# Will this change to a Trainium2 kernel pass its check?

The kernel runs 3 model parts in a row (gptneo, yuan, nllbd) on the 8 cores of one Trainium2 chip. It is written with Tile and Bass and kept as a source tree under src/, which a build step joins into one file. The check builds it, runs it in the instruction-level simulator with the race detector on, and compares the outputs with a reference. The source before the change passes.

## The change

~~~diff
--- a/src/nllbd/residual.py
+++ b/src/nllbd/residual.py
@@ -9,7 +9,7 @@
     pe, act, dve = nc.tensor, nc.scalar, nc.vector
     acc, load, at = mem["n_y"], (W_O, W_CO)[i], first(WIDTHS, ("nllbd_b_o", "nllbd_b_co")[i])
     pe.wait_ge(sem["n_xc"], 2 * i)
-    pe.wait_ge(sem["n_meme"], 5)
+    pe.wait_ge(sem["n_meme"], 4 + i)
     products.row(core, acc, mem["brow"][0:1, at : at + 128])
     pe.wait_ge(sem["n_x"], i)
     products.add(core, acc, [mem["y1_own"][:, 0:128]] if i == 0 else [mem["n_x_bf"], mem["n_x_lo"]])
--- a/src/nllbd/sources.py
+++ b/src/nllbd/sources.py
@@ -27,6 +27,7 @@
     pe, act, mem, sem = core.nc.tensor, core.nc.scalar, core.mem, core.sem
     pe.wait_ge(sem[RING_NAMES[W_CV % RING]], 16 * (W_CV // RING + 1))
     pe.wait_ge(sem["n_meme"], 4)
+    pe.wait_ge(sem["n_xc"], 2)
     at = first(WIDTHS, "nllbd_b_cv")
     for c in range(3):
         for r in range(8):
--- a/src/schedule.py
+++ b/src/schedule.py
@@ -42,15 +42,13 @@
     scores.new(core)
     rotary.expand(core, 1)
     softmax.run(core, 0)
-    scores.cached(core, 1, range(16))
+    scores.cached(core, 1, range(32))
     softmax.new_value(core, 0)
-    sources.flip(core)
-    scores.cached(core, 1, range(16, 32))
-    sources.keys(core)
-    sources.values(core)
     values.run(core, 0, range(2))
     softmax.run(core, 1)
     values.close(core, 0)
+    sources.flip(core)
+    sources.keys(core)
     softmax.new_value(core, 1)
     values.run(core, 1, range(4))
     values.close(core, 1)
@@ -75,7 +73,8 @@
     norms.send(core, 1, mem["n_x"], mem["n_x_bf"])
     residual.keep(core, 0)
     stream.issue(core, core.nc.scalar, nllbd.late(core, "c"), nllbd.W_CO)
-    warm.run(core, 8, "n_pt0", w)
+    sources.values(core)
+    warm.run(core, 2, "n_pt0", w)
     norms.project(core, 1)
     output.send(core)
     queries.run(core, 1)
~~~

## Review

In what order are the phases issued around the three changed places in lines 1 to 80 of src/schedule.py, and which calls stand between the moved ones?

~~~text
$ cat -n src/schedule.py | sed -n '1,80p'
1	from src.common import consts, exchange, stream, vectors, warm
2	from src.gptneo import down, norm, reduce, up
3	from src.gptneo import plan as gptneo
4	from src.nllbd import attend, ffn, prepare, queries, residual, sources
5	from src.nllbd import norm as norms
6	from src.nllbd import plan as nllbd
7	from src.nllbd import reduce as total
8	from src.yuan import keys, output, project, rotary, scores, softmax, values
9	from src.yuan import plan as yuan
10	SEMS = consts.NAMES + stream.RING_NAMES + vectors.NAMES + gptneo.SEMS + yuan.SEMS + nllbd.SEMS
11	REMOTE = nllbd.REMOTE
12	SLOTS = exchange.SLOTS + gptneo.SLOTS + yuan.SLOTS + nllbd.SLOTS
13	def run(core):
14	    gptneo.load_input(core)
15	    vectors.load(core)
16	    yuan.load_gain(core)
17	    mem, sync = core.mem, core.nc.sync
18	    stream.issue(core, sync, gptneo.stream(core), gptneo.UP)
19	    stream.issue(core, sync, yuan.stream(core, sync.partition_id(), nllbd.sources(core), nllbd.projections(core)), gptneo.END)
20	    consts.build(core)
21	    norm.run(core)
22	    pid = core.nc.gpsimd.partition_id()
23	    gptneo.own_input(core, pid)
24	    vectors.own_gains(core, pid)
25	    consts.build_late(core)
26	    up.run(core)
27	    vectors.spread_turns(core)
28	    down.run(core)
29	    reduce.send_parts(core)
30	    keys.transpose(core, range(0, 8))
31	    reduce.run(core)
32	    output.residual(core, pid)
33	    keys.transpose(core, range(8, 16))
34	    warm.run(core, 16, "y_sc0", mem["y_k0"][:, 0, :])
35	    project.run(core)
36	    rotary.turn(core)
37	    rotary.flip(core)
38	    prepare.columns(core)
39	    for n in range(16, 32):
40	        scores.cached(core, 0, [2 * n - 32, 2 * n - 31])
41	        keys.transpose(core, [n])
42	    scores.new(core)
43	    rotary.expand(core, 1)
44	    softmax.run(core, 0)
45	    scores.cached(core, 1, range(16))
46	    softmax.new_value(core, 0)
47	    sources.flip(core)
48	    scores.cached(core, 1, range(16, 32))
49	    sources.keys(core)
50	    sources.values(core)
51	    values.run(core, 0, range(2))
52	    softmax.run(core, 1)
53	    values.close(core, 0)
54	    softmax.new_value(core, 1)
55	    values.run(core, 1, range(4))
56	    values.close(core, 1)
57	    values.send(core)
58	    prepare.rows(core, 0)
59	    warm.run(core, 5, "warm", core.mem["y_v1"][:, 0, :])
60	    output.run(core, 0)
61	    norms.send(core, 0, core.mem["y1_own"][:, 0:128], core.mem["y1_own"][:, 0:128])
62	def decode(core):
63	    mem = core.mem
64	    w = mem["n_w_qkv"].rearrange("p r n -> p (r n)")[:, 0:512]
65	    stream.issue(core, core.nc.scalar, nllbd.late(core, "a"), nllbd.W_O)
66	    warm.run(core, 8, "n_rowp", w)
67	    norms.project(core, 0)
68	    total.clear(core)
69	    queries.run(core, 0)
70	    attend.run(core, 0)
71	    prepare.rows(core, 1)
72	    output.run(core, 1)
73	    warm.run(core, 2, "n_pt0", w)
74	    residual.add(core, 0)
75	    norms.send(core, 1, mem["n_x"], mem["n_x_bf"])
76	    residual.keep(core, 0)
77	    stream.issue(core, core.nc.scalar, nllbd.late(core, "c"), nllbd.W_CO)
78	    warm.run(core, 8, "n_pt0", w)
79	    norms.project(core, 1)
80	    output.send(core)
~~~

The printed lines show the old order: flip, second score half, keys, values, then values.run at 47 to 51. What do flip, keys and values of sources.py wait on, write and increment?

~~~text
$ cat -n src/nllbd/sources.py | sed -n '1,60p'
1	from src.common.stream import RING, RING_NAMES
2	from src.common.vectors import WIDTHS, first
3	from src.nllbd.plan import MEM, W_CK, W_CV
4	def flip(core):
5	    pe, act, mem, sem = core.nc.tensor, core.nc.scalar, core.mem, core.sem
6	    pe.wait_ge(sem[RING_NAMES[MEM % RING]], 16 * (MEM // RING + 1))
7	    pe.wait_ge(sem["y_kta"], 11)
8	    pe.wait_ge(sem["y_ktv"], 21)
9	    act.wait_ge(sem["y_sc"], 32)
10	    for c in range(3):
11	        for r in range(8):
12	            x = pe.transpose(mem[f"n_memp{c}"][:, r, :], mem["n_mem"][:, c, r::8], mem["ident"])
13	        x.then_inc(sem["n_mem"], 1)
14	        act.wait_ge(sem["n_mem"], c + 1)
15	        act.copy(mem["n_memT"][:, :, c, :], mem[f"n_memp{c}"]).then_inc(sem["n_meme"], 1)
16	def keys(core):
17	    pe, act, mem, sem = core.nc.tensor, core.nc.scalar, core.mem, core.sem
18	    pe.wait_ge(sem[RING_NAMES[W_CK % RING]], 16 * (W_CK // RING + 1))
19	    pe.wait_ge(sem["n_meme"], 3)
20	    for r in range(8):
21	        pe.matmul(mem["n_memk"], mem["n_w_ck"][:, r, :], mem["n_memT"][:, r].rearrange("p c t -> p (c t)"), start=r == 0, stop=False)
22	    at = first(WIDTHS, "nllbd_b_ck")
23	    pe.matmul(mem["n_memk"], mem["brow"][0:1, at : at + 128], mem["ones"][0:1, 0:1].to_broadcast([1, 384]), start=False, stop=True).then_inc(sem["n_mem"], 1)
24	    act.wait_ge(sem["n_mem"], 4)
25	    act.copy(mem["n_ckT"], mem["n_memk"]).then_inc(sem["n_meme"], 1)
26	def values(core):
27	    pe, act, mem, sem = core.nc.tensor, core.nc.scalar, core.mem, core.sem
28	    pe.wait_ge(sem[RING_NAMES[W_CV % RING]], 16 * (W_CV // RING + 1))
29	    pe.wait_ge(sem["n_meme"], 4)
30	    at = first(WIDTHS, "nllbd_b_cv")
31	    for c in range(3):
32	        for r in range(8):
33	            pe.matmul(mem["n_memv"][:, c, :], mem["n_memT"][:, r, c, :], mem["n_w_cv"][:, r, :], start=c == 0 and r == 0, stop=False, skip_group_check=True)
34	        x = pe.matmul(mem["n_memv"][:, c, :], mem["ones"][0:1, :], mem["brow"][0:1, at : at + 128], start=False, stop=True, skip_group_check=True)
35	    x.then_inc(sem["n_mem"], 1)
36	    act.wait_ge(sem["n_mem"], 5)
37	    act.copy(mem["n_cv"], mem["n_memv"]).then_inc(sem["n_meme"], 1)
~~~

The diff alters the n_meme count in residual.py from 5 to 4 + i. What do the functions of residual.py wait on, write and increment?

~~~text
$ cat -n src/nllbd/residual.py | sed -n '1,60p'
1	from src.common import products
2	from src.common.exchange import ARRIVED
3	from src.common.stream import RING, RING_NAMES
4	from src.common.types import ALU
5	from src.common.vectors import WIDTHS, first
6	from src.nllbd.plan import W_CO, W_O
7	def add(core, i):
8	    nc, mem, sem = core.nc, core.mem, core.sem
9	    pe, act, dve = nc.tensor, nc.scalar, nc.vector
10	    acc, load, at = mem["n_y"], (W_O, W_CO)[i], first(WIDTHS, ("nllbd_b_o", "nllbd_b_co")[i])
11	    pe.wait_ge(sem["n_xc"], 2 * i)
12	    pe.wait_ge(sem["n_meme"], 5)
13	    products.row(core, acc, mem["brow"][0:1, at : at + 128])
14	    pe.wait_ge(sem["n_x"], i)
15	    products.add(core, acc, [mem["y1_own"][:, 0:128]] if i == 0 else [mem["n_x_bf"], mem["n_x_lo"]])
16	    pe.wait_ge(sem[RING_NAMES[load % RING]], 16 * (load // RING + 1))
17	    pe.wait_ge(sem[("n_mix_a", "n_mix_c")[i]], ARRIVED)
18	    w = mem[("n_w_o", "n_w_co")[i]]
19	    products.chain(core, acc, [(mem["n_mixes"][:, r, :], w[:, r, :]) for r in range(8)], start=False).then_inc(sem["n_xs"], 1)
20	    act.wait_ge(sem["n_xs"], i + 1)
21	    act.copy(mem["n_x_bf"], acc).then_inc(sem["n_xc"], 1)
22	    dve.wait_ge(sem["n_xc"], 2 * i + 1)
23	    dve.tensor_copy(mem["n_x"], acc).then_inc(sem["n_xc"], 1)
24	def keep(core, i):
25	    dve, mem, sem = core.nc.vector, core.mem, core.sem
26	    dve.wait_ge(sem["n_xc"], 2 * i + 2)
27	    dve.tensor_tensor(mem["n_x_lo"], mem["n_x"], mem["n_x_bf"], ALU.subtract).then_inc(sem["n_x"], 1)
~~~

Lines 11 and 12 of residual.py and lines 28, 29 and 36 of sources.py gave waits of add and values; the late loads of set c are issued just before the moved values. Where in src/ are the tiles of the sources, the late weights and the accumulators placed and read?

~~~text
$ grep -rnE 'n_memv|n_memk|n_memp|n_memT|n_mem"|n_cv|n_ckT|n_w_cv|n_w_ck|n_w_co|n_w_down|n_w_o|n_w_up|"n_y"' src
src/nllbd/norm.py:29:    w, rows = mem[("n_w_qkv", "n_w_cq", "n_w_up")[i]], mem["n_rows"][:, :, COL[site] : COL[site] + WIDTH[site]]
src/nllbd/reduce.py:8:    acc, at = mem["n_y"], first(WIDTHS, "nllbd_b_down")
src/nllbd/sources.py:12:            x = pe.transpose(mem[f"n_memp{c}"][:, r, :], mem["n_mem"][:, c, r::8], mem["ident"])
src/nllbd/sources.py:13:        x.then_inc(sem["n_mem"], 1)
src/nllbd/sources.py:14:        act.wait_ge(sem["n_mem"], c + 1)
src/nllbd/sources.py:15:        act.copy(mem["n_memT"][:, :, c, :], mem[f"n_memp{c}"]).then_inc(sem["n_meme"], 1)
src/nllbd/sources.py:21:        pe.matmul(mem["n_memk"], mem["n_w_ck"][:, r, :], mem["n_memT"][:, r].rearrange("p c t -> p (c t)"), start=r == 0, stop=False)
src/nllbd/sources.py:23:    pe.matmul(mem["n_memk"], mem["brow"][0:1, at : at + 128], mem["ones"][0:1, 0:1].to_broadcast([1, 384]), start=False, stop=True).then_inc(sem["n_mem"], 1)
src/nllbd/sources.py:24:    act.wait_ge(sem["n_mem"], 4)
src/nllbd/sources.py:25:    act.copy(mem["n_ckT"], mem["n_memk"]).then_inc(sem["n_meme"], 1)
src/nllbd/sources.py:33:            pe.matmul(mem["n_memv"][:, c, :], mem["n_memT"][:, r, c, :], mem["n_w_cv"][:, r, :], start=c == 0 and r == 0, stop=False, skip_group_check=True)
src/nllbd/sources.py:34:        x = pe.matmul(mem["n_memv"][:, c, :], mem["ones"][0:1, :], mem["brow"][0:1, at : at + 128], start=False, stop=True, skip_group_check=True)
src/nllbd/sources.py:35:    x.then_inc(sem["n_mem"], 1)
src/nllbd/sources.py:36:    act.wait_ge(sem["n_mem"], 5)
src/nllbd/sources.py:37:    act.copy(mem["n_cv"], mem["n_memv"]).then_inc(sem["n_meme"], 1)
src/nllbd/plan.py:4:SEMS = ["n_gb", "n_rows", "n_rowa", "n_rowv", "n_mem", "n_meme", "n_pay", "n_payt", "n_paye", "n_stat", "n_u", "n_post"]
src/nllbd/plan.py:16:    return [(core.mem["n_mem"], core.ins["nllbd_mem"][:, :].rearrange("(c p) d -> p c d", p=128), [("y_qkv", 2)]), *w]
src/nllbd/ffn.py:22:            x = pe.matmul(mem[f"n_dn{n}"], mem["n_hidT"][:, m, :], mem["n_w_down"][:, m, 512 * n : 512 * n + 512], start=m == 0, stop=m == 3)
src/nllbd/prepare.py:16:    w, ps, cols = mem[("n_w_qkv", "n_w_cq", "n_w_up")[i]], mem["n_rowp"][:, : WIDTH[site]], slice(COL[site], COL[site] + WIDTH[site])
src/nllbd/attend.py:8:    n, kT, small = 128 * BLOCKS[i], mem[("n_kT", "n_ckT")[i]], mem["small"]
src/nllbd/attend.py:9:    value = (lambda c: mem["n_out"][:, 256:384]) if i == 0 else (lambda c: mem["n_cv"][:, c, :])
src/nllbd/residual.py:10:    acc, load, at = mem["n_y"], (W_O, W_CO)[i], first(WIDTHS, ("nllbd_b_o", "nllbd_b_co")[i])
src/nllbd/residual.py:18:    w = mem[("n_w_o", "n_w_co")[i]]
src/common/arena.py:17:    "n_w_up": (R4, (8, 512), BF),
src/common/arena.py:18:    "n_w_down": (R4 + 8 * KB, (4, 1024), BF),
src/common/arena.py:19:    "n_memT": (R4 + 22 * KB, (8, 3, 128), BF),
src/common/arena.py:49:    "n_mem": (R8, (3, 1024), BF),
src/common/arena.py:73:    "n_ckT": (R4 + 29 * KB, (384,), BF),
src/common/arena.py:74:    "n_cv": (R4 + 30 * KB, (3, 128), BF),
src/common/arena.py:126:    **{f"n_memp{c}": ((4, 5, 7)[c], (8, 128), BF) for c in range(3)},
src/common/arena.py:127:    "n_memk": (5, (384,), F32),
src/common/arena.py:128:    "n_memv": (7, (3, 128), F32),
src/common/arena.py:129:    "n_y": (7, (128,), F32),
src/yuan/plan.py:21:        cols = ins["yuan_w_o"][:, bass.ds(pid * 128 + 1024 * c, 128)].rearrange("(k p) n -> p k n", p=128)
~~~

Which files does src/ contain, so that the memory map and the banks can be found?

~~~text
$ wc -l src/*
    1 src/NAME
  206 src/build.py
  131 src/common/arena.py
   19 src/common/consts.py
   10 src/common/core.py
   30 src/common/exchange.py
   25 src/common/flip.py
   33 src/common/memory.py
   16 src/common/norm.py
    9 src/common/products.py
    9 src/common/softmax.py
    9 src/common/stream.py
    4 src/common/types.py
   40 src/common/vectors.py
    5 src/common/warm.py
    5 src/gptneo/config.py
   25 src/gptneo/down.py
   22 src/gptneo/norm.py
   17 src/gptneo/plan.py
   21 src/gptneo/reduce.py
   27 src/gptneo/up.py
   36 src/main.py
   46 src/nllbd/attend.py
   11 src/nllbd/config.py
   32 src/nllbd/ffn.py
   42 src/nllbd/norm.py
   22 src/nllbd/plan.py
   35 src/nllbd/prepare.py
   18 src/nllbd/queries.py
   26 src/nllbd/reduce.py
   27 src/nllbd/residual.py
   37 src/nllbd/sources.py
   94 src/schedule.py
    4 src/yuan/config.py
   31 src/yuan/keys.py
   28 src/yuan/output.py
   26 src/yuan/plan.py
   30 src/yuan/project.py
   51 src/yuan/rotary.py
   24 src/yuan/scores.py
   39 src/yuan/softmax.py
   29 src/yuan/values.py
 1352 total
~~~

The lower part of the map holds n_memp in banks 4, 5 and 7, n_memk in bank 5 and n_memv in bank 7. Which other tiles lie in banks 4, 5 and 7?

~~~text
$ cat -n src/common/arena.py | sed -n '77,131p'
77	    "y0": (R8 + 22 * KB, (8, 256), BF),
78	    "y1": (R8 + 26 * KB, (8, 256), BF),
79	    "brow": (R8 + 30 * KB, (3072,), BF),
80	    "y0_own": (R8 + 36 * KB, (256,), BF),
81	    "y_mix_own": (R8 + 36 * KB + 512, (2, 128), BF),
82	    "y1_own": (R8 + 37 * KB, (256,), BF),
83	    "y0_res": (R8 + 37 * KB + 512, (2, 128), BF),
84	    "x_own": (R8 + 38 * KB, (256,), BF),
85	    "vrow": (R8 + 38 * KB + 512, (128,), BF),
86	    "mask": (R8 + 38 * KB + 768, (128,), BF),
87	    "ident": (R8 + 39 * KB, (128,), BF),
88	    "ones": (R8 + 39 * KB + 256, (128,), BF),
89	    "cs": (R8 + 39 * KB + 512, (2, 64), BF),
90	    "vec": (R8 + 40 * KB, (80,), F32),
91	    "vec_bf": (R8 + 40 * KB + 384, (80,), BF),
92	    "small": (R8 + 40 * KB + 576, (40,), F32),
93	    "y_gain": (R8 + 40 * KB + 832, (16,), F32),
94	    "y_gain_bf": (R8 + 40 * KB + 896, (16,), BF),
95	    "half": (R8 + 40 * KB + 736, (1,), F32),
96	    "gown": (R8 + 40 * KB + 768, (3,), F32),
97	}
98	SBUF = REGIONS | GPTNEO | YUAN | NLLBD | KEPT
99	PSUM = {
100	    "vec_p": (7, (80,), BF),
101	    "cs_p": (7, (128,), F32),
102	    **{f"t{i}": (i, (4, 128), BF) for i in range(4)},
103	    **{f"g_dn{i}": (i, (2, 256), F32) for i in range(4)},
104	    **{f"g_up{i}": (4 + i, (4, 128), F32) for i in range(2)},
105	    "g_y0": (6, (256,), F32),
106	    **{f"y_kt{i}": ((4, 5, 7)[i], (2, 512), BF) for i in range(3)},
107	    "y_qk": (6, (4, 2, 64), F32),
108	    "y_v": (0, (256,), F32),
109	    "y_tp": (1, (6, 128), BF),
110	    "y_sn": (1, (2, 128), F32),
111	    "y_pn": (1, (128,), F32),
112	    **{f"y_sc{i}": (2 + i, (128,), F32) for i in range(2)},
113	    **{f"y_mx{i}": ((0, 6)[i], (128,), F32) for i in range(2)},
114	    **{f"y_y1{c}": ((2, 5)[c], (128,), F32) for c in range(2)},
115	    "n_u0": (0, (256,), F32),
116	    "n_u1": (4, (256,), F32),
117	    "n_mx": (0, (128,), F32),
118	    "n_payp": (1, (128,), BF),
119	    "n_qp": (1, (128,), BF),
120	    "n_kp": (5, (128,), BF),
121	    **{f"n_htp{c}": ((1, 5)[c], (2, 128), BF) for c in range(2)},
122	    **{f"n_sc{h}": (2 + h, (384,), F32) for h in range(2)},
123	    **{f"n_dn{h}": (2 + h, (512,), F32) for h in range(2)},
124	    **{f"n_pt{h}": (4 + h, (3, 128), BF) for h in range(2)},
125	    "n_rowp": (6, (512,), F32),
126	    **{f"n_memp{c}": ((4, 5, 7)[c], (8, 128), BF) for c in range(3)},
127	    "n_memk": (5, (384,), F32),
128	    "n_memv": (7, (3, 128), F32),
129	    "n_y": (7, (128,), F32),
130	    "warm": (5, (512,), F32),
131	}
~~~

What does src/yuan/values.py wait on, which accumulators does it start, and what does it increment?

~~~text
$ cat -n src/yuan/values.py | sed -n '1,29p'
1	from src.common.exchange import gather
2	from src.common.stream import RING, RING_NAMES
3	from src.common.types import ALU
4	from src.yuan.plan import PARTS, V0, V1
5	def run(core, s, chunks):
6	    pe, mem, sem = core.nc.tensor, core.mem, core.sem
7	    acc, v, px = mem[f"y_mx{s}"], mem[f"y_v{s}"], mem["y_px"]
8	    if chunks[0] == 0:
9	        pe.wait_ge(sem["y_soft"], 8 * s + 8)
10	        pe.wait_ge(sem["y_qkv"], 2)
11	    for c in chunks:
12	        i = (V0, V1)[s] + c
13	        pe.wait_ge(sem[RING_NAMES[i % RING]], 16 * (i // RING + 1))
14	        for g in range(*PARTS[s][c]):
15	            for j in range(4):
16	                x = pe.matmul(acc[:, g::32], v[:, g, 128 * j : 128 * j + 128], px[:, s, g, j, :], start=g == j == 0, stop=j == 3, skip_group_check=True)
17	    if PARTS[s][chunks[-1]][1] == 32:
18	        x.then_inc(sem["y_mx"], 1)
19	def close(core, s):
20	    dve, mem, sem = core.nc.vector, core.mem, core.sem
21	    dve.wait_ge(sem["y_pv"], s + 1)
22	    dve.wait_ge(sem["y_mx"], s + 1)
23	    own = mem["y_mix_own"].rearrange("p h (s g l) -> p s h g l", s=2, l=2)[:, s]
24	    pv = mem["y_pv"][:, s].rearrange("p (h g l) -> p h g l", h=2, l=2)
25	    dve.tensor_tensor(own, mem[f"y_mx{s}"].rearrange("p (l h g) -> p h g l", l=2, h=2), pv, ALU.add).then_inc(sem["y_mix"], 1)
26	def send(core):
27	    core.nc.gpsimd.wait_ge(core.sem["y_mix"], 2)
28	    own = core.mem["y_mix_own"].rearrange("p h b -> p (h b)")
29	    gather(core, core.mem["y_mix"].rearrange("p r h b -> p r (h b)"), own, "y_mixes", "sent")
~~~

The schedule places softmax.run for index 0 ahead of the scores of index 1 and softmax.new_value between or after them. What does src/yuan/softmax.py read, write and wait on?

~~~text
$ cat -n src/yuan/softmax.py | sed -n '1,39p'
1	from src.common.softmax import exponentials, shares
2	from src.common.types import ALU, FREE
3	from src.yuan.config import SCALE
4	def run(core, s):
5	    nc, mem, sem = core.nc, core.mem, core.sem
6	    act, dve = nc.scalar, nc.vector
7	    sc, row, p, pb, pt, small = (mem[n] for n in (f"y_sc{s}", "y_s", "y_p", "y_pb", "y_pt", "small"))
8	    at, soft = 8 * s, sem["y_soft"]
9	    dve.wait_ge(sem["y_sn"], 1)
10	    dve.scalar_tensor_tensor(p[:, 0:128], mem["y_sn"][:, s, :], 1.0, mem["ident"], ALU.mult, ALU.mult, accum_out=row[:, 128:129])
11	    dve.wait_ge(sem["y_sc"], 32 * s + 32)
12	    dve.tensor_copy(row[:, 0:128], sc).then_inc(soft, 1)
13	    dve.wait_ge(soft, at + 1)
14	    dve.reduce_max(small[:, 4:5], row[:, 0:129], FREE).then_inc(soft, 1)
15	    dve.wait_ge(soft, at + 2)
16	    dve.tensor_scalar(small[:, 5:6], small[:, 4:5], -SCALE, None, ALU.mult).then_inc(soft, 1)
17	    act.wait_ge(soft, at + 3)
18	    exponentials(core, p[:, 0:129], row[:, 0:129], small[:, 5:6], SCALE, small[:, 6:7]).then_inc(sem["y_exp"], 1)
19	    dve.wait_ge(sem["y_exp"], s + 1)
20	    shares(core, [(pb, p[:, 0:128]), (small[:, 8:9], p[:, 128:129])], small[:, 6:7], small[:, 7:8], "y_soft", at + 3)
21	    dve.wait_ge(soft, at + 5)
22	    dve.transpose(pt.rearrange("p j g -> p (j g)"), pb).then_inc(soft, 1)
23	    dve.wait_ge(soft, at + 7)
24	    dve.wait_ge(sem["zeros"], 1)
25	    for i in range(4):
26	        quad = slice(32 * i, 32 * i + 32)
27	        x = dve.tensor_copy(mem["y_px"][quad, s, :, :, i], pt[quad].rearrange("p j g -> p g j"))
28	    x.then_inc(soft, 1)
29	def new_value(core, s):
30	    pe, dve, mem, sem = core.nc.tensor, core.nc.vector, core.mem, core.sem
31	    dve.wait_ge(sem["y_soft"], 8 * s + 8)
32	    dve.wait_ge(sem["y_pn"], s)
33	    dve.tensor_scalar(mem["y_diag"], mem["ident"], mem["small"][:, 8:9], None, ALU.mult).then_inc(sem["y_dg"], 1)
34	    pe.wait_ge(sem["y_dg"], s + 1)
35	    pe.matmul(mem["y_pn"], mem["ones"], mem["y_diag"], start=True, stop=True).then_inc(sem["y_pn"], 1)
36	    dve.wait_ge(sem["y_pn"], s + 1)
37	    pn = mem["y_pn"].rearrange("p (l h g) -> p h g l", l=2, h=2)
38	    vT = mem["y_vT"].rearrange("p h (s g l) -> p s h g l", s=2, l=2)[:, s]
39	    dve.tensor_tensor(mem["y_pv"][:, s].rearrange("p (h g l) -> p h g l", h=2, l=2), pn, vT, ALU.mult).then_inc(sem["y_pv"], 1)
~~~

The lines show n_memk and warm both in bank 5, and the wait of values for n_meme 4 at line 29 used to stand on the tensor engine right after keys. Does prepare.rows for index 0 give the tensor engine a wait on the scalar engine's later work before warm is written?

~~~text
$ cat -n src/nllbd/prepare.py | sed -n '1,35p'
1	from src.common.stream import RING, RING_NAMES
2	from src.common.vectors import ROWS, WIDTHS, first
3	from src.nllbd.config import BIAS, COL, SITES, WIDTH
4	from src.nllbd.plan import W_CQ, W_QKV, W_UP
5	def columns(core):
6	    pool, mem, sem = core.nc.gpsimd, core.mem, core.sem
7	    pool.wait_ge(sem["y_qkv"], 2)
8	    for s in SITES:
9	        for j, v in enumerate("gb"):
10	            at = first(ROWS, f"nllbd_{v}_{s}")
11	            vec = mem["vec_bf"][:, at : at + 8].unsqueeze(2).to_broadcast([128, 8, 64])
12	            pool.tensor_copy(mem[f"n_gb_{s}"][:, :, j, :], vec).then_inc(sem["n_gb"], 1)
13	def rows(core, i):
14	    pe, act, dve, mem, sem = core.nc.tensor, core.nc.scalar, core.nc.vector, core.mem, core.sem
15	    site = SITES[i]
16	    w, ps, cols = mem[("n_w_qkv", "n_w_cq", "n_w_up")[i]], mem["n_rowp"][:, : WIDTH[site]], slice(COL[site], COL[site] + WIDTH[site])
17	    for load in (range(W_QKV, W_QKV + 3), [W_CQ], [W_UP])[i]:
18	        pe.wait_ge(sem[RING_NAMES[load % RING]], 16 * (load // RING + 1))
19	    pe.wait_ge(sem["n_gb"], 6)
20	    pe.wait_ge(sem["y_mix"], 2)
21	    pe.wait_ge(sem["n_rowa"], i)
22	    pe.wait_ge(sem["n_rowv"], i)
23	    b = first(WIDTHS, BIAS[site])
24	    for r in range(8):
25	        if r == 7:
26	            pe.matmul(ps[64:128], mem["ones"][0:1, 0:64], mem["brow"][0:1, b : b + WIDTH[site]], start=False, stop=False)
27	        gb = mem[f"n_gb_{site}"][:, r].rearrange("p v c -> p (v c)")
28	        x = pe.matmul(ps, gb, w[:, r, :], start=r == 0, stop=r == 7)
29	    x.then_inc(sem["n_rows"], 1)
30	    for eng, half, j, done in ((act, ps[0:64], 0, "n_rowa"), (dve, ps[64:128], 1, "n_rowv")):
31	        eng.wait_ge(sem["n_rows"], i + 1)
32	        for to in (slice(0, 64), slice(64, 128)):
33	            out = mem["n_rows"][to, j, cols]
34	            x = act.copy(out, half) if eng is act else dve.tensor_copy(out, half)
35	        x.then_inc(sem[done], 1)
~~~

The tile warm lies in bank 5 with n_memk. Does warm.run wait on anything, or does it write the bank at once?

~~~text
$ cat -n src/common/warm.py | sed -n '1,5p'
1	def run(core, n, bank, data):
2	    pe, mem = core.nc.tensor, core.mem
3	    out = mem.whole(bank)
4	    for _ in range(n):
5	        pe.matmul(out, mem["ident"], data, start=True, stop=True)
~~~

prepare.rows for index 0 waits on n_rowa at 0, y_mix, n_gb and load rings, and warm.run has no wait, so nothing read orders warm after the scalar copy of n_memk. The remaining question on bank 5 is whether mem.whole adds anything between keys and the warm matrices. Does src/common/memory.py insert an order or a lifetime for a tile?

~~~text
$ grep -rnE . src/common/memory.py
1:from src.common.arena import PSUM, SBUF, TOP
2:from src.common.types import F32, U8
3:class Memory:
4:    def __init__(self, nc):
5:        self.nc, self.placed, self.named = nc, {}, set()
6:        slab = nc.alloc_sbuf_tensor("arena", [128, TOP], U8)
7:        self.base = nc.lookup_mls(slab).memorylocations[0].addr
8:        self.banks = [nc.alloc_psum_tensor(f"bank{i}", [128, 512], F32) for i in range(8)]
9:    def __getitem__(self, name):
10:        self.named.add(name)
11:        if name not in self.placed:
12:            if name in SBUF:
13:                at, shape, dtype = SBUF[name]
14:                self.placed[name] = self.nc.alloc_sbuf_tensor_at(name, [128, *shape], dtype, offset=self.base + at)[:]
15:            else:
16:                self.placed[name] = self.in_bank(*PSUM[name])
17:        return self.placed[name]
18:    def whole(self, name):
19:        self.named.add(name)
20:        return self.banks[PSUM[name][0]][:]
21:    def in_bank(self, bank, shape, dtype):
22:        flat = self.banks[bank][:]
23:        flat = flat if dtype == F32 else flat.bitcast(dtype)
24:        n = 1
25:        for d in shape:
26:            n *= d
27:        dims = "abc"[: len(shape)]
28:        sizes = dict(zip(dims, shape))
29:        return flat[:, :n].rearrange(f"p ({' '.join(dims)}) -> p {' '.join(dims)}", **sizes)
30:    def touched(self):
31:        names = sorted(self.named)
32:        banks = {PSUM[n][0] for n in names if n in PSUM}
33:        return [self.placed[n] for n in names if n in SBUF] + [self.banks[b][:] for b in sorted(banks)]
~~~

mem.whole notes the name and returns the bank; it adds no wait. Does src/main.py wrap the phases in anything that would add an order between the tensor engine and the scalar engine?

~~~text
$ cat -n src/main.py | sed -n '1,36p'
1	from concourse.mybir import EngineType
2	from src import schedule
3	from src.common import exchange
4	from src.common.core import Core
5	ALL = ("core_a", "core_b", "hbm")
6	def input_shard_spec():
7	    cols, rows, vec = (None, ALL), (ALL, None), (ALL,)
8	    spec = {"gptneo_w_up": cols, "gptneo_b_up": vec, "gptneo_b_down": vec, "gptneo_w_down": rows}
9	    spec |= {f"yuan_w_{n}": cols for n in "qkv"}
10	    spec |= {f"yuan_{n}_past": (None, ALL, None, None) for n in "kv"}
11	    for n in ("q", "k", "v", "o", "cq", "ck", "cv", "co", "up", "down"):
12	        spec[f"nllbd_w_{n}"] = rows if n == "down" else cols
13	        spec[f"nllbd_b_{n}"] = vec
14	    return spec
15	def tile_stack_gptneo_yuan_nllbd_kernel(tc, ins, outs):
16	    nc = tc.nc
17	    core = Core(tc, ins, schedule.SEMS, schedule.REMOTE)
18	    mem = core.mem
19	    with exchange.opened(core, schedule.SLOTS) as cc:
20	        core.open(cc, schedule.SLOTS)
21	        with tc.tile_critical(name="layers"):
22	            schedule.run(core)
23	        with tc.tile_critical(name="decode", sync_engine=EngineType.Pool):
24	            schedule.decode(core)
25	        done = {}
26	        mem.named.clear()
27	        with tc.tile_critical(name="finish", sync_engine=EngineType.Pool, done=done):
28	            schedule.finish(core)
29	            nc.gpsimd.nop().then_inc(core.sem["n_end"], 1)
30	            done[core.sem["n_end"], 1] = mem.touched()
31	        tc.no_sync_barrier()
32	    nc.sync.dma_start(outs[0][:, :], mem["y0"].rearrange("p r f -> p (r f)"))
33	    for c in range(2):
34	        half = outs[1][:, 1024 * c : 1024 * c + 1024].rearrange("p (r f) -> p r f", r=8)
35	        nc.sync.dma_start(half, mem["y1"][:, :, 128 * c : 128 * c + 128])
36	    nc.scalar.dma_start(outs[2][:, :], mem["y2"].rearrange("p r f -> p (r f)"))
~~~

src/main.py showed lines 21 to 22 putting keys and warm in one critical section. What is left is the unguarded bank 5, where the scalar copy of n_memk meets the writes of warm.

## Verdict

1. The change moves flip and keys behind values.close 0, and values into decode behind residual.keep 0.
2. Bank 7 (n_memp2, n_memv, n_y): residual.py waits for n_meme 4, after the flip copies; values waits for n_xc 2, after both n_y copies; residual 1 waits for n_meme 5. Bank 7 is closed.
3. Bank 5 (n_memk, warm, y_y11, n_kp): the scalar engine copies n_memk at sources.py line 25. Before, values waited for n_meme 4 on the tensor engine directly after keys, so later writes of bank 5 followed that copy.
4. Now new_value 1 waits for y_dg, values.run 1 for y_soft 16 and rings, and prepare.rows 0 for rings, n_gb, y_mix and zero counts. The softmax 1 exponentials precede the copy on the scalar engine, so none of these includes it. warm.run (schedule.py line 59) writes all of bank 5 without a wait.
5. This weighs most: the copy's read and the warm write are unordered, however late warm runs. The result is a data race.

Forecast: data race.

## The check

~~~text
tile_stack_gptneo_yuan_nllbd.py: 40 modules, 1187 lines
E   concourse.bass_interp.WorkerRaceCondition: Worker process crashed during simulation: 1 (exit code 1), 2 (exit code 1), 3 (exit code 1), 4 (exit code 1), 5 (exit code 1), 6 (exit code 1), 7 (exit code 1), 8 (exit code 1)
E   Worker 1 raised bass_rust.PsumBankConflict: PSUM bank conflict (core 0): PE WRITE(bank5) and the earlier Activation READ(bank5) both use PSUM bank 5, partitions 0-31, and nothing orders them: the earlier instruction is Activation instruction #64 and engine PE is only synchronized with Activation instructions through #63. Two engines may not access one 2048-byte PSUM bank within the same 32-partition quadrant at the same time, reads included and whether or not their bytes overlap (here partitions 0-127 on Activation and 0-127 on PE): the bank is one single-ported RAM per partition and the hardware does not arbitrate. On trn2 the NEFF runs to completion and NRT reports TRAINIUM_NC_ERROR_TYPE_PSUM_COLLISION (NRT_EXEC_COMPLETED_WITH_ERR, code 1004), a colliding read can return corrupted data and a colliding Activation or DVE write is mostly dropped; measured for every pairing of a PE write, an Activation read or write and a DVE read or write in one block, clean across quadrants and across banks. Order the two with a semaphore wait, or put them on different banks. (neuron-cc's schedul
E   Prior Instruction I-1589 : ACT TensorCopy wait:S[n_mem]>=4 out=[dt.bfloat16@timed_kernel/n_ckT_1588_set:[[384, 128], [1, 384]]] in=[dt.float32@bank5_set:[[512, 128], [1, 384]]]  update:S[n_meme]++1 layer=timed_kernel
E   Current Instruction I-1759 :  PE Matmult out=[dt.float32@bank5_set:[[512, 128], [1, 512]]] in=[dt.bfloat16@timed_kernel/y_v1_156_set:[[16384, 128], [1, 512]], dt.bfloat16@timed_kernel/ident_212_set:[[128, 128], [1, 128]]] start_tensor_calc=True stop_tensor_calc=True tile_size=(128, 128) tile_position=(0, 0)  layer=timed_kernel
E   Prior READ AP: PhysicalAccessPattern(ap=[[512, 128], [1, 384]], offset=0, dtype=dt.float32, dynamic_ap_info=None, memref='bank5', memsetref='bank5_set', shape_register=None, bass_ap=None)
E   Current WRITE AP: PhysicalAccessPattern(ap=[[512, 128], [1, 512]], offset=0, dtype=dt.float32, dynamic_ap_info=None, memref='bank5', memsetref='bank5_set', shape_register=None, bass_ap=None)
E   Prior Instruction Traceback:
E     File "test_sim_stack_gptneo_yuan_nllbd.py", line 1161, in test_tile_stack_gptneo_yuan_nllbd
E       _rtest()
E     File "test_sim_stack_gptneo_yuan_nllbd.py", line 867, in test_tile_stack_gptneo_yuan_nllbd
E       _ret = tile_stack_gptneo_yuan_nllbd_kernel(tc, ins, outs)
E     File "src/main.py:22, in tile_stack_gptneo_yuan_nllbd_kernel
E       schedule__run(core)
E     File "src/schedule.py:51, in schedule__run
E       nllbd_sources__keys(core)
E     File "src/nllbd/sources.py:25, in nllbd_sources__keys
E       act.copy(mem["n_ckT"], mem["n_memk"]).then_inc(sem["n_meme"], 1)
E   Current Instruction Traceback:
E     File "test_sim_stack_gptneo_yuan_nllbd.py", line 1161, in test_tile_stack_gptneo_yuan_nllbd
E       _rtest()
E     File "test_sim_stack_gptneo_yuan_nllbd.py", line 867, in test_tile_stack_gptneo_yuan_nllbd
E       _ret = tile_stack_gptneo_yuan_nllbd_kernel(tc, ins, outs)
E     File "src/main.py:22, in tile_stack_gptneo_yuan_nllbd_kernel
E       schedule__run(core)
E     File "src/schedule.py:57, in schedule__run
E       common_warm__run(core, 5, "warm", core.mem["y_v1"][:, 0, :])
E     File "src/common/warm.py:5, in common_warm__run
E       pe.matmul(out, mem["ident"], data, start=True, stop=True)
E   (The other workers' errors are in this exception's `raised`, and on stderr.)
1 failed
~~~

## Finding the cause

The check answered with PsumBankConflict on bank 5 between sources.py line 25 and schedule.py line 57 of the changed file. This run is to find out whether one wait for n_meme 4 before warm orders the pair, and whether anything else is reported.

The message names the scalar copy of n_memk to n_ckT (sources.py line 25, in keys) and the warm matmul (schedule.py line 57, warm.py line 5), both in bank 5, with the tensor engine synchronized only through scalar instruction 63 while the copy is 64. Before the change, the wait for n_meme 4 in values came right after keys on the tensor engine and ordered every later write of bank 5 after that copy. The change moved sources.values to decode behind residual.keep 0. Between keys and warm the tensor engine now waits only in new_value 1, values.run 1 and prepare.rows 0, on counts that do not include the copy: the softmax 1 exponentials stand before it on the scalar engine.

~~~diff
--- a/src/schedule.py
+++ b/src/schedule.py
@@ -54,6 +54,7 @@
     values.close(core, 1)
     values.send(core)
     prepare.rows(core, 0)
+    core.nc.tensor.wait_ge(core.sem["n_meme"], 4)
     warm.run(core, 5, "warm", core.mem["y_v1"][:, 0, :])
     output.run(core, 0)
     norms.send(core, 0, core.mem["y1_own"][:, 0:128], core.mem["y1_own"][:, 0:128])
~~~

The kernel likely passes. The copy follows keys and the softmax 1 exponentials, neither of which needs warm, so the new wait closes no cycle; it orders warm, n_kp and y_y11 after the copy. values then writes bank 7 after the n_xc wait, as the change intends.

~~~text
tile_stack_gptneo_yuan_nllbd.py: 40 modules, 1188 lines
Relative error of output 0 in the simulator: 2.730e-03
Relative error of output 1 in the simulator: 3.998e-03
Relative error of output 2 in the simulator: 6.322e-03
1 passed
~~~

## Why

In src/nllbd/sources.py, keys fills n_memk in PSUM bank 5, and the scalar engine copies it to n_ckT, raising n_meme to 4. Before the change, values followed keys, and its tensor-engine wait for n_meme 4 stood ahead of the warm.run call before output.run 0, which writes all of bank 5. The change moved values into decode, behind that call. Adding only a tensor-engine wait for n_meme 4 before it made the check pass.

The verdict found the unordered pair but slipped in step 5, which called the result a data race: the check raised PsumBankConflict, for two engines using one bank with nothing ordering them.

Here the kernel failed when no tensor-engine wait for the scalar copy of n_memk stood between keys and those warm writes, and passed when one stood there.

Read before the verdict: src/schedule.py:1-80, src/nllbd/sources.py:1-60, src/nllbd/residual.py:1-60, src/common/arena.py:77-131, src/yuan/values.py:1-29, src/yuan/softmax.py:1-39, src/nllbd/prepare.py:1-35, src/common/warm.py:1-5, src/main.py:1-36.
